# Will this change to a Trainium2 kernel pass its check?

The kernel runs 3 model parts in a row (sdxl, openelm, qwen317) on the 8 cores of one Trainium2 chip. It is written with Tile and Bass and kept as a source tree under src/, which a build step joins into one file. The check builds it, runs it in the instruction-level simulator with the race detector on, and compares the outputs with a reference. The source before the change passes.

## The change

~~~diff
--- a/src/openelm/plan.py
+++ b/src/openelm/plan.py
@@ -55,7 +55,7 @@
     *[use(f"o_h2T_all{half}", "x_e", [8, 192], "s_red1", ("o_ffn0", "q_in")[half], 1536 * half) for half in range(2)],
     use("o_part_all0", "x_a", [8, 384], "o_in", "o_red0"),
     use("o_part_all1", "x_d", [8, 384], "o_wo", "q_ffn"),
-    use("o_y_all0", "x_b", [8, 384], "q_in", "end"),
+    use("o_y_all0", "x_g", [8, 384], "q_in", "end"),
     use("o_y_all1", "x_e", [8, 384], "q_ffn", "end"),
 ]
 
--- a/src/schedule.py
+++ b/src/schedule.py
@@ -85,7 +85,8 @@
     resume(k, "s_red1")
     k.arena.set_banks(tr=(0, 1), mm=(2, 3, 6), bg=(4, 5), wide=(6, 3), acc=(7,), stat=(7,), warm=(7,))
     k.filler.add(ffn.background(k, 0, "bg"))
-    k.filler.take(5)
+    k.filler.take(4)
+    warm(k, 1)
     ffn.reduce(k, 1, y1)
     ffn.send_out(k, 1)
 def openelm(k):
@@ -103,19 +104,19 @@
     o_attn.attend(k)
     at(k, "o_wo")
     o_attn.project(k)
-    k.filler.drain()
+    k.filler.take(3)
     k.nc.gpsimd.memset(k.tile("s_y_all0")[:, 0, 0:1], 0.0)
-    ffn.send_parts(k, 0)
+    ffn.send_part(k, 0, 0)
     k.exchange.settle(2)
     warm(k, 2)
     resume(k, "o_ffn0")
     o_ffn.critical(k, 0, "mm")
-    k.exchange.settle(3)
+    k.filler.drain()
+    ffn.send_part(k, 0, 1)
+    k.exchange.settle(2)
     k.stream.gate(k.exchange.gates())
-    ffn.reduce(k, 0)
-    ffn.send_out(k, 0)
     k.filler.add(o_ffn.background(k, 1, "bg"))
-    k.filler.take(4)
+    k.filler.take(3)
     y1 = o_ffn.begin(k, 0, "wide")
     at(k, "o_red0")
     o_ffn.total(k, 0, y1)
@@ -123,13 +124,14 @@
     q_inputs.run(k, y1)
     k.exchange.settle()
     k.stream.gate(k.exchange.gates(early=True))
-    k.filler.drain()
-    o_ffn.send_parts(k, 1)
+    ffn.reduce(k, 0)
+    k.filler.take(3)
+    ffn.send_out(k, 0)
 def qwen(k):
     at(k, "q_ffn")
     k.arena.set_banks(tr=(0, 1), mm=(2, 3, 6, 7), bg=(4, 5), wide=(0, 1), warm=(4,))
     ffn.store(k, 0)
-    q_ffn.run(k, lambda: None, lambda: k.exchange.to_first("o_y_all0", k.tile("o_y0")[0:64]))
+    q_ffn.run(k, lambda: (k.filler.drain(), o_ffn.send_parts(k, 1)), lambda: k.exchange.to_first("o_y_all0", k.tile("o_y0")[0:64]))
     o_ffn.store(k, 0)
     y2 = q_ffn.begin(k)
     y1 = o_ffn.begin(k, 1, "bg")
--- a/src/sdxl/ffn.py
+++ b/src/sdxl/ffn.py
@@ -37,12 +37,13 @@
     firsts = [hidden(k, 1, half) for half in range(2)]
     parts = [(k.tile(f"s_part1{half}"), half, down(k, 1, half)) for half in range(2)]
     pipeline.mlp(k, banks, [k.whole(n) for n in dict.fromkeys(names)], k.tile("s_hid1"), [k.tile(f"s_act{n}") for n in range(5)], firsts, parts)
-    send_parts(k, 1)
+    for half in range(2):
+        send_part(k, 1, half)
     k.exchange.settle()
-def send_parts(k, par):
-    for half, name in enumerate((f"s_part_all{par}", f"s_part_all{par}:1")):
-        dst = k.tile(f"s_part_all{par}")[64 * half : 64 * half + 64, :, :]
-        k.exchange.scatter(name, k.tile(f"s_part{par}{half}")[:], "R (S q) j c -> S (j q) R c", dst=dst, critical=par == 1)
+def send_part(k, par, half):
+    name = (f"s_part_all{par}", f"s_part_all{par}:1")[half]
+    dst = k.tile(f"s_part_all{par}")[64 * half : 64 * half + 64, :, :]
+    k.exchange.scatter(name, k.tile(f"s_part{par}{half}")[:], "R (S q) j c -> S (j q) R c", dst=dst, critical=par == 1)
 def begin(k, par, group, more=True):
     ps, x2, row = k.bank(group, [P, cfg.QUARTER]), k.tile("s_x2"), bias_row(k, "sdxl_b_down")
     for jj in range(2):
--- a/src/sdxl/oproj.py
+++ b/src/sdxl/oproj.py
@@ -3,7 +3,7 @@
 from src.common.norms import layer_norm_pair
 from src.common.order import warm
 from src.common.rows import affine, halves, project, strides, turned
-from src.common.vectors import LISTS, column, turn
+from src.common.vectors import column
 from src.sdxl import config as cfg
 def row_banks(k):
     return [k.bank("row", [P, 320])[:] for _ in range(2)]
@@ -17,7 +17,7 @@
     for c, out in enumerate(outs):
         chain(nc, out, ((place[:, r % 2, c, :], got[:, r, :]) for r in range(8)), first=False)
     h2, h2T = k.tile("s_h2"), k.tile("s_h2T")
-    layer_norm_pair(k, halves(h2), outs, cfg.EPS, "s_ln2", lambda: warm(k, 3), lambda: [*map(lambda which: turn(k, which), LISTS), warm(k, 3)], True)
+    layer_norm_pair(k, halves(h2), outs, cfg.EPS, "s_ln2", lambda: warm(k, 3), lambda: warm(k, 6), True)
     for out, ps in zip(halves(x1), outs):
         nc.scalar.copy(out, ps)
     view, tmp = (lambda t: t[:].rearrange("p m (j i) -> p m j i", j=2)), k.tile("s_ln2_t")
--- a/src/sdxl/plan.py
+++ b/src/sdxl/plan.py
@@ -18,9 +18,9 @@
     region("vectors_rows", [128], BF16, "start", "s_oproj"),
     region("vectors3_rows", [384], BF16, "start", "s_oproj"),
     region("vectors5_rows", [640], BF16, "start", "s_oproj"),
-    region("vectors", [11], F32, "s_oproj", "q_in"),
-    region("vectors3", [15], F32, "s_oproj", "q_in"),
-    region("vectors5", [40], F32, "s_oproj", "s_ln3"),
+    region("vectors", [11], F32, "s_attn", "q_in"),
+    region("vectors3", [15], F32, "s_attn", "q_in"),
+    region("vectors5", [40], F32, "s_attn", "s_ln3"),
     region("bias_rows", [3, 1280], BF16, "start", "q_in"),
     region("group_sums", [3, 128], F32, "start", "end"),
     region("sums_tmp", [64], F32, "start", "start"),
@@ -39,7 +39,7 @@
     *[region(f"s_wcq{j}{part}", [2 + part, 1280], BF16, "start", "s_cq", ("s_attn", "s_oproj")[j * part]) for j in range(2) for part in range(2)],
     *[region(f"s_wco{j}{part}", [2 + part, 1280], BF16, "s_attn", "s_co", "s_oproj") for j in range(2) for part in range(2)],
     *[region(f"s_w{n}{j}", [5, 640], BF16, "s_oproj", "o_wo") for n in ("gate", "up") for j in range(2)],
-    *[region(f"s_wdown{n}", [3 - n, 1280], BF16, "s_cq", "o_wo", ("s_cq", "s_ffn1")[n]) for n in range(2)],
+    *[region(f"s_wdown{n}", [3 - n, 1280], BF16, "s_cq", "o_ffn0", ("s_cq", "s_ffn1")[n]) for n in range(2)],
 ]
 WORK = [
     *[region(f"s_xt{t}", [1280], BF16, "start", "s_ln1") for t in range(2)],
@@ -80,14 +80,14 @@
     *[region(f"s_h3T{n}", [10, 32 if n == "0" else 16], BF16, "s_ln3", "s_red1") for n in ("10", "11", "0")],
     *[region(f"s_act{n}", [256], BF16, "s_ffn1", "o_wo") for n in range(5)],
     region("s_hid1", [5, 256], BF16, "s_ffn1", "s_ffn1"),
-    region("s_hid0", [5, 256], BF16, "s_red1", "o_wo"),
+    region("s_hid0", [5, 256], BF16, "s_red1", "o_ffn0"),
     *[region(f"s_part1{half}", [4, 320], BF16, "s_ffn1", "o_qkv") for half in range(2)],
     *[region(f"s_part0{half}", [4, 320], BF16, "s_red1", "q_in") for half in range(2)],
     region("s_y1", [320], BF16, "s_red1", "o_red0"),
-    region("s_begun0", [320], F32, "s_ln3", "o_red0"),
+    region("s_begun0", [320], F32, "s_ln3", "q_in"),
     region("s_y0", [320], BF16, "o_ffn0", "q_ffn"),
 ]
-BUFFERS = [region(name, [n], BF16, "start", "end") for name, n in (("x_a", 3072), ("x_b", 3072), ("x_c", 2560), ("x_d", 3072), ("x_e", 3072), ("x_f", 2560))]
+BUFFERS = [region(name, [n], BF16, "start", "end") for name, n in (("x_a", 3072), ("x_b", 3072), ("x_c", 2560), ("x_d", 3072), ("x_e", 3072), ("x_f", 2560), ("x_g", 3072))]
 REGIONS = CONSTANTS + SMALL + WEIGHTS + WORK + BUFFERS
 USES = [
     use("s_kv_peer", "x_f", [1418], "start", "s_attn"),
@@ -96,7 +96,7 @@
     *[use(f"s_h3T_all1{half}", "x_d", [8, 160], "s_oproj", "s_ffn1", 1280 * half) for half in range(2)],
     use("s_h3T_all0", "x_c", [8, 320], "s_oproj", "o_wo"),
     use("s_part_all1", "x_a", [8, 320], "s_cq", "s_red1"),
-    use("s_part_all0", "x_b", [8, 320], "s_co", "o_red0"),
+    use("s_part_all0", "x_b", [8, 320], "s_co", "q_in"),
     use("s_y_all1", "x_f", [8, 320], "s_oproj", "o_attn"),
     use("s_y_all0", "x_f", [8, 320], "o_wo", "end"),
 ]
--- a/src/sdxl/selfattn.py
+++ b/src/sdxl/selfattn.py
@@ -1,4 +1,4 @@
-from src.common import pipeline
+from src.common import pipeline, vectors
 from src.common.core import ACT, ALU, BF16, P, X
 from src.common.order import warm
 from src.sdxl.qkv import keys, values
@@ -64,6 +64,8 @@
             mix(k, 2 * n - 1, outs)
         if n - 1 in LAST:
             finish(k, LAST[n - 1], outs)
+            for which in vectors.LISTS:
+                vectors.turn(k, which)
     lines(k, 0)
     mix(k, 8, outs)
     mix(k, 9, outs)
~~~

## Review

The diff reorders sends, reductions and drains in src/schedule.py and moves several regions between phases. This look reads lines 75 to 154 of src/schedule.py, where three of the diff's 13 hunks land. Which calls stand before and after each moved send, settle, gate and drain, and which phase does each at or resume name?

~~~text
$ cat -n src/schedule.py | sed -n '75,154p'
75	    ffn.norm_and_gather(k)
76	    resume(k, "s_ffn1")
77	    k.arena.set_banks(tr=(0, 1), mm=(4, 5, 2, 3), wide=(6,), stat=(7,), warm=(7,))
78	    o_load.rope(k)
79	    o_load.mask(k)
80	    q_inputs.place(k)
81	    ffn.keep(k, 0, ffn.begin(k, 0, "mm", more=False))
82	    y1 = ffn.begin(k, 1, "wide")
83	    warm(k, 7)
84	    ffn.critical(k, "mm")
85	    resume(k, "s_red1")
86	    k.arena.set_banks(tr=(0, 1), mm=(2, 3, 6), bg=(4, 5), wide=(6, 3), acc=(7,), stat=(7,), warm=(7,))
87	    k.filler.add(ffn.background(k, 0, "bg"))
88	    k.filler.take(5)
89	    ffn.reduce(k, 1, y1)
90	    ffn.send_out(k, 1)
91	def openelm(k):
92	    k.arena.now = AT["o_in"]
93	    o_load.pad(k)
94	    k.stream.pump()
95	    ffn.store(k, 1)
96	    k.nc.gpsimd.memset(k.tile("o_V")[:, :, :, 64:65], 1.0)
97	    o_inputs.run(k)
98	    at(k, "o_qkv")
99	    o_qkv.run(k)
100	    at(k, "o_kv")
101	    o_qkv.share_kv(k)
102	    resume(k, "o_attn", early=True)
103	    o_attn.attend(k)
104	    at(k, "o_wo")
105	    o_attn.project(k)
106	    k.filler.drain()
107	    k.nc.gpsimd.memset(k.tile("s_y_all0")[:, 0, 0:1], 0.0)
108	    ffn.send_parts(k, 0)
109	    k.exchange.settle(2)
110	    warm(k, 2)
111	    resume(k, "o_ffn0")
112	    o_ffn.critical(k, 0, "mm")
113	    k.exchange.settle(3)
114	    k.stream.gate(k.exchange.gates())
115	    ffn.reduce(k, 0)
116	    ffn.send_out(k, 0)
117	    k.filler.add(o_ffn.background(k, 1, "bg"))
118	    k.filler.take(4)
119	    y1 = o_ffn.begin(k, 0, "wide")
120	    at(k, "o_red0")
121	    o_ffn.total(k, 0, y1)
122	    at(k, "q_in")
123	    q_inputs.run(k, y1)
124	    k.exchange.settle()
125	    k.stream.gate(k.exchange.gates(early=True))
126	    k.filler.drain()
127	    o_ffn.send_parts(k, 1)
128	def qwen(k):
129	    at(k, "q_ffn")
130	    k.arena.set_banks(tr=(0, 1), mm=(2, 3, 6, 7), bg=(4, 5), wide=(0, 1), warm=(4,))
131	    ffn.store(k, 0)
132	    q_ffn.run(k, lambda: None, lambda: k.exchange.to_first("o_y_all0", k.tile("o_y0")[0:64]))
133	    o_ffn.store(k, 0)
134	    y2 = q_ffn.begin(k)
135	    y1 = o_ffn.begin(k, 1, "bg")
136	    o_ffn.total(k, 1, y1)
137	    k.nc.vector.tensor_copy(k.tile("o_y1")[0:64], y1)
138	    warm(k, 12)
139	    k.exchange.to_first("o_y_all1", k.tile("o_y1")[0:64])
140	    o_ffn.store(k, 1, "sa", behind=[*k.exchange.waits, *k.stream.sections])
141	    at(k, "q_out")
142	    q_ffn.finish(k, y2)
143	    q_ffn.store(k)
144	def run_all(tc, ins, outs):
145	    k = Core(tc, ins, outs)
146	    with tc.sbuf_pool(name="arena", bufs=1) as sbuf, tc.psum_pool(name="banks", bufs=1) as psum, tc.manual_schedule():
147	        k.arena = Arena(sbuf, psum, REGIONS + o_plan.REGIONS + q_plan.REGIONS, USES + o_plan.USES + q_plan.USES)
148	        loads = {**load.weights(k), **o_load.weights(k), **q_load.weights(k)}
149	        k.stream = Stream(k, [(name, loads[name]) for name in LOADS])
150	        k.exchange, k.filler, k.sems = Exchange(k), Filler(), Sems(k)
151	        sdxl(k)
152	        openelm(k)
153	        qwen(k)
154	        k.exchange.close()
~~~

Lines 106 to 127 of src/schedule.py show the old code settling counts 2 and 3 around o_ffn.critical before the reduce; the change moves the reduce into q_in after a bare settle. This look reads the exchange, reached from k.exchange.settle and scatter in the diff. In src/common/exchange.py, who increments each count, and what do settle, gates and to_first wait on?

~~~text
$ cat -n src/common/exchange.py | sed -n '1,80p'
1	from concourse import mybir
2	from concourse.replica_groups import get_cc_xor_peer_info
3	from src.common.core import CORES
4	GROUPS = [list(range(CORES))]
5	PIECES = {"s_op_all": 2, "s_part_all1": 2, "s_part_all0": 2, "q_part_all": 2}
6	class Exchange:
7	    def __init__(self, k):
8	        self.k, self.block, self.cc, self.sems, self.flying, self.sent, self.arrivals = k, None, None, {}, [], {}, []
9	        self.waits = []
10	    def open(self, sends):
11	        uses = self.k.arena.uses.values()
12	        names = [f"{u.name}:{n}" if n else u.name for u in uses for n in range(PIECES.get(u.name, 1))]
13	        tiles = [self.k.tile(n) for n in dict.fromkeys(u.buffer for u in uses)]
14	        self.block = self.k.tc.collective(replica_groups=GROUPS, shared_outs=[t[:] for t in tiles], sems=len(names) + sends)
15	        self.cc = self.block.__enter__()
16	        self.sems, self.local = dict(zip(names, self.cc.sems)), list(self.cc.sems[len(names) :])
17	    def settle(self, count=None):
18	        now, self.flying = (self.flying, []) if count is None else (self.flying[:count], self.flying[count:])
19	        for name, local, inc, src in now:
20	            assert self.k.arena.regions[name].last >= self.k.arena.now, f"{name} is gone, its packets may not be"
21	            self.sent[local] = self.cc.wait_inc(local, inc, acquire_for_writing=[src], block_collective=True)
22	            self.waits.append(self.sent[local].ins)
23	    def gates(self, early=False):
24	        waits, self.arrivals = self.arrivals, []
25	        sent = [self.sent.get(local, arrival) for local, arrival in waits]
26	        return sent, sent if early else [arrival for _, arrival in waits]
27	    def close(self):
28	        self.settle()
29	        assert not self.local, f"{len(self.local)} sends less than planned"
30	        self.block.__exit__(None, None, None)
31	    def _broadcast(self, name, src, dst, critical, **form):
32	        dst, local = self.k.tile(name)[:] if dst is None else dst, self.local.pop()
33	        inc = self.cc.remote_dma_broadcast_einops(dst, src, remote_sem=self.sems[name], local_sem=local, **form)
34	        self._announce(name, inc, local, self.k.nc.gpsimd.remote_dma_broadcast_local_sem_inc, src, dst, critical)
35	    def _announce(self, name, inc, local, local_inc, src, dst, critical=True):
36	        source = next(n for n, t in self.k.tiles.items() if t.tensor.name == src.tensor.name)
37	        self.flying.append((source, local, local_inc, src))
38	        arrival = self.cc.wait_inc(self.sems[name], inc, acquire=[dst])
39	        self.waits.append(arrival.ins)
40	        if critical:
41	            self.arrivals.append((local, arrival))
42	    def gather(self, name, src, pattern, dst=None, critical=True):
43	        self._broadcast(name, src, dst, critical, repeat=pattern)
44	    def scatter(self, name, src, pattern, dst=None, critical=True):
45	        self._broadcast(name, src, dst, critical, rearrange=pattern)
46	    def swap(self, name, src):
47	        dst, sem, local = self.k.tile(name)[:], self.sems[name], self.local.pop()
48	        for arm in self.k.tc.SwitchCoreId([mybir.EngineType.Pool], n=128):
49	            peer = get_cc_xor_peer_info(arm.logical, 1)
50	            engines = bin(peer.peer_dma_mask).count("1")
51	            self.cc.remote_dma(dst, src, remote_sem=sem, local_sem=local, pid=peer.peer_pid, routing_id=peer.peer_routing_id, dma_engine_mask=peer.peer_dma_mask)
52	        self._announce(name, engines, local, engines, src, dst)
53	    def to_first(self, name, src):
54	        dst, sem = self.k.tile(name)[0 : src.shape[0]], self.sems[name]
55	        for arm in self.k.tc.SwitchCoreId([mybir.EngineType.Pool], n=128):
56	            rank = arm.logical % CORES
57	            if rank:
58	                peer = get_cc_xor_peer_info(arm.logical, rank)
59	                self.cc.remote_dma(dst[:, rank, :], src, remote_sem=sem, pid=peer.peer_pid, routing_id=peer.peer_routing_id, dma_engine_mask=peer.peer_dma_mask)
60	            else:
61	                peers = [get_cc_xor_peer_info(arm.logical + r, r) for r in range(1, CORES)]
62	                self.k.nc.gpsimd.tensor_copy(dst[:, 0, :], src)
63	                self.cc.wait_inc(sem, sum(bin(p.peer_dma_mask).count("1") for p in peers), acquire=[dst])
~~~

Lines 17 to 22 of src/common/exchange.py show settle popping self.flying in send order and asserting the source region's last phase against arena.now; lines 23 to 26 collect arrivals of critical sends. Line 20 reads k.arena, and the diff alters region spans, so this look reads src/common/arena.py. How are regions placed, and what frees or refuses a tile?

~~~text
$ cat -n src/common/arena.py | sed -n '1,80p'
1	from concourse import mybir
2	from src.common.stages import ORDER
3	SBUF_BYTES = 191 * 1024
4	BANKS = 8
5	BANK_BYTES = 2048
6	SIZES = {mybir.dt.float32: 4, mybir.dt.bfloat16: 2}
7	class Region:
8	    def __init__(self, name, shape, dtype, first, last, load=None):
9	        self.name, self.shape, self.dtype, self.first, self.last, self.offset = name, shape, dtype, first, last, None
10	        self.load = first if load is None else load
11	        size = SIZES[dtype]
12	        for n in shape[1:]:
13	            size *= n
14	        self.bytes = -(-size // 32) * 32
15	    def meets(self, other):
16	        return self.first <= other.last and other.first <= self.last
17	class Use:
18	    def __init__(self, name, buffer, shape, first, last, at=0):
19	        self.name, self.buffer, self.shape, self.first, self.last, self.at, self.size = name, buffer, shape, first, last, at, 1
20	        for n in shape:
21	            self.size *= n
22	    def view(self, tile):
23	        dims = "abcd"[: len(self.shape)]
24	        sizes = dict(zip(dims, self.shape))
25	        return tile[:, self.at : self.at + self.size].rearrange(f"p ({' '.join(dims)}) -> p {' '.join(dims)}", **sizes)
26	    def meets(self, other):
27	        apart = self.at >= other.at + other.size or other.at >= self.at + self.size
28	        return self.buffer == other.buffer and not apart and self.first <= other.last and other.first <= self.last
29	WEIGHTS = [(1, 1), (1, 0.5), (0.5, 0.5), (2, 1), (1, 2), (0, 1), (1, 0), (0.25, 0.5), (0.5, 1)]
30	def pack(regions, capacity=SBUF_BYTES):
31	    for n, (a, b) in enumerate(WEIGHTS):
32	        try:
33	            return place(sorted(regions, key=lambda r: -(r.bytes**a) * (r.last - r.first + 1) ** b), capacity)
34	        except MemoryError as e:
35	            if n == len(WEIGHTS) - 1:
36	                raise e
37	def place(regions, capacity):
38	    placed = []
39	    for r in regions:
40	        busy = sorted((o.offset, o.offset + o.bytes) for o in placed if o.meets(r))
41	        at = 0
42	        for lo, hi in busy:
43	            if at + r.bytes <= lo:
44	                break
45	            at = max(at, hi)
46	        if at + r.bytes > capacity:
47	            raise MemoryError(f"no room for {r.name} ({r.bytes} bytes, stages {r.first} to {r.last}) at {at}")
48	        r.offset = at
49	        placed.append(r)
50	    return {r.name: r for r in regions}
51	class Arena:
52	    def __init__(self, sbuf, psum, regions, uses):
53	        self.sbuf, self.psum, self.regions, self.now, self.serial = sbuf, psum, pack(regions), 0, 0
54	        self.banks, self.turn, self.uses = {}, {}, {u.name: u for u in uses}
55	        for u in uses:
56	            for other in uses:
57	                assert u is other or not u.meets(other), f"{u.name} and {other.name} meet in {u.buffer}"
58	    def check(self, name):
59	        r = self.uses[name] if name in self.uses else self.regions[name]
60	        assert r.first <= self.now <= r.last, f"{name} is planned for {ORDER[r.first]} to {ORDER[r.last]}, not {ORDER[self.now]}"
61	    def tile(self, name):
62	        r = self.regions[name]
63	        return self.sbuf.tile(list(r.shape), r.dtype, name=name, offset=r.offset)
64	    def set_banks(self, **groups):
65	        self.banks, self.turn = groups, dict.fromkeys(groups, 0)
66	    def bank(self, group, shape, dtype=mybir.dt.float32):
67	        choice = self.banks[group]
68	        first = choice[self.turn[group] % len(choice)]
69	        self.turn[group] += 1
70	        self.serial += 1
71	        return self.psum.tile(list(shape), dtype, name=f"{group}_{self.serial}", offset=first * BANK_BYTES)
~~~

Lines 26 to 28 and 55 to 57 of src/common/arena.py show uses in one buffer being asserted apart by elements or by inclusive phases, lines 58 to 60 refusing a tile outside its phases, and line 47 raising MemoryError. The diff lengthens s_part_all0 in x_b to q_in. Which other uses lie in each buffer, and in what phases?

~~~text
$ grep -rnE 'use\(|ORDER =|ORDER\b.*\[|^AT |AT =|STAGES|LISTS|def warm|def resume|def at\(' src
src/sdxl/crossattn.py:11:    project(k, outs, ORDER, lambda n: h2T[:, n[1], 64 * n[0] : 64 * n[0] + 64], weight, cfg.SPLIT, between=lambda: ckv.turn(k, 0))
src/sdxl/plan.py:6:def use(name, buffer, shape, first, last, at=0):
src/sdxl/plan.py:93:    use("s_kv_peer", "x_f", [1418], "start", "s_attn"),
src/sdxl/plan.py:94:    use("s_op_all", "x_a", [8, 320], "start", "s_oproj"),
src/sdxl/plan.py:95:    use("s_ckv_all", "x_b", [8, 2, 160], "start", "s_cattn"),
src/sdxl/plan.py:96:    *[use(f"s_h3T_all1{half}", "x_d", [8, 160], "s_oproj", "s_ffn1", 1280 * half) for half in range(2)],
src/sdxl/plan.py:97:    use("s_h3T_all0", "x_c", [8, 320], "s_oproj", "o_wo"),
src/sdxl/plan.py:98:    use("s_part_all1", "x_a", [8, 320], "s_cq", "s_red1"),
src/sdxl/plan.py:99:    use("s_part_all0", "x_b", [8, 320], "s_co", "o_red0"),
src/sdxl/plan.py:100:    use("s_y_all1", "x_f", [8, 320], "s_oproj", "o_attn"),
src/sdxl/plan.py:101:    use("s_y_all0", "x_f", [8, 320], "o_wo", "end"),
src/sdxl/oproj.py:6:from src.common.vectors import LISTS, column, turn
src/sdxl/oproj.py:20:    layer_norm_pair(k, halves(h2), outs, cfg.EPS, "s_ln2", lambda: warm(k, 3), lambda: [*map(lambda which: turn(k, which), LISTS), warm(k, 3)], True)
src/sdxl/oproj.py:35:    project(k, outs, ORDER, lambda n: mT[:, n[1], 64 * n[0] : 64 * n[0] + 64], weight, cfg.SPLIT, bias="sdxl_b_co")
src/sdxl/oproj.py:38:ORDER = [(j, m) for m in range(5) for j in range(2)]
src/qwen317/plan.py:22:    use("q_hT_all", "x_c", [8, 256], "o_ffn0", "q_ffn"),
src/qwen317/plan.py:23:    use("q_part_all", "x_a", [8, 256], "q_in", "q_out"),
src/qwen317/plan.py:24:    use("q_y_all", "x_c", [8, 256], "q_out", "end"),
src/schedule.py:29:def at(k, stage):
src/schedule.py:32:def resume(k, stage, early=False, behind=None):
src/common/stages.py:1:ORDER = [
src/common/stages.py:5:AT = {name: n for n, name in enumerate(ORDER)}
src/common/arena.py:60:        assert r.first <= self.now <= r.last, f"{name} is planned for {ORDER[r.first]} to {ORDER[r.last]}, not {ORDER[self.now]}"
src/common/order.py:17:def warm(k, count, cols=512, ps=None):
src/common/vectors.py:3:LISTS = {
src/common/vectors.py:11:    return sum(rows for _, _, rows, _ in LISTS[which])
src/common/vectors.py:14:    for which, entries in LISTS.items():
src/common/vectors.py:22:    stride, rows, each = STRIDES[which], rows_of(which), LISTS[which][0][2]
src/common/vectors.py:33:    for other, _, rows, _ in LISTS[which]:
src/openelm/plan.py:54:    use("o_kvT_all", "x_d", [8, 96], "s_red1", "o_attn"),
src/openelm/plan.py:55:    *[use(f"o_h2T_all{half}", "x_e", [8, 192], "s_red1", ("o_ffn0", "q_in")[half], 1536 * half) for half in range(2)],
src/openelm/plan.py:56:    use("o_part_all0", "x_a", [8, 384], "o_in", "o_red0"),
src/openelm/plan.py:57:    use("o_part_all1", "x_d", [8, 384], "o_wo", "q_ffn"),
src/openelm/plan.py:58:    use("o_y_all0", "x_b", [8, 384], "q_in", "end"),
src/openelm/plan.py:59:    use("o_y_all1", "x_e", [8, 384], "q_ffn", "end"),
~~~

src/sdxl/plan.py:93-101, src/openelm/plan.py:54-59 and src/qwen317/plan.py:22-24 show no two uses that overlap in both elements and inclusive phases once o_y_all0 moves to x_g. But s_h3T_all0 ends at o_wo and the filler now drains in o_ffn0. From ffn.background in the diff, this look reads src/sdxl/ffn.py: which filler piece reads which tile, and what do reduce, send_out and store touch?

~~~text
$ cat -n src/sdxl/ffn.py | sed -n '1,80p'
1	from src.common import mlp, pipeline
2	from src.common.core import ACT, P
3	from src.common.linear import chain
4	from src.common.norms import layer_norm_pair
5	from src.common.order import warm
6	from src.common.rows import halves, strides, turned
7	from src.common.vectors import bias_row, column
8	from src.sdxl import config as cfg
9	def norm_and_gather(k):
10	    x2, h3 = k.tile("s_x2"), k.tile("s_h3")
11	    layer_norm_pair(k, halves(h3), halves(x2), cfg.EPS, "s_ln3", lambda: warm(k, 3), lambda: warm(k, 6))
12	    turn = turned(k, strides(h3, 5))[:].rearrange("p m (j h r q) -> p (m j) h r q", j=2, h=2, r=2)
13	    tmp = k.tile("s_ln3_t")
14	    view = lambda ap: ap.rearrange("p k (h q) -> p k h q", q=16)
15	    for name, halves_of in (("10", slice(0, 1)), ("11", slice(1, 2)), ("0", slice(0, 2))):
16	        own, par, n = k.tile(f"s_h3T{name}"), int(name[0]), 16 * (halves_of.stop - halves_of.start)
17	        gain, bias = (column(k, f"sdxl_{v}_m", "vectors5").unsqueeze(2).to_broadcast([P, 10, n]) for v in "gb")
18	        k.nc.vector.tensor_mul(view(tmp[:, :, 0:n]), turn[:, :, halves_of, par, :], view(gain))
19	        k.nc.vector.tensor_add(own[:], tmp[:, :, 0:n], bias)
20	        k.exchange.gather(f"s_h3T_all{name}", own[:].rearrange("p k n -> p (k n)"), "R p c -> S p R c", critical=par == 1)
21	    k.exchange.settle()
22	def hidden(k, par, half=None):
23	    hT = k.tile("s_h3T_all0" if half is None else f"s_h3T_all1{half}")
24	    lo, tokens = (0, 256) if half is None else (128 * half, 128)
25	    own = lambda t: t[..., lo : lo + tokens]
26	    rhs = lambda n: hT[:, :, 16 * n : 16 * n + 16] if half is not None else hT[:, :, n * 32 : (n + 1) * 32].rearrange("p r (h q) -> p h r q", h=2)
27	    weight = lambda i, n, cols: k.tile(f"s_w{('gate', 'up')[i]}{n % 2}")[:, n // 2, cols]
28	    acts, bias = [own(k.tile(f"s_act{n}")) for n in range(5)], tuple(column(k, f"sdxl_b_{n}") for n in ("gate", "up"))
29	    return k.tile(f"s_hid{par}")[:, :, lo : lo + tokens], tokens, cfg.KT, rhs, weight, range(0, cfg.HID, P), ACT.Gelu_apprx_tanh, acts, bias
30	def down(k, par, half):
31	    hid, part = k.tile(f"s_hid{par}"), k.tile(f"s_part{par}{half}")
32	    lhs = lambda mt: hid[:, mt, half * P : (half + 1) * P]
33	    rhs = lambda c, mt: k.tile(f"s_wdown{mt // 3}")[:, mt % 3, c * 320 : (c + 1) * 320]
34	    return [part[:, j, :] for j in range(4)], lhs, rhs, cfg.HT, cfg.QUARTER
35	def critical(k, banks):
36	    names = ["s_h3T_all10", "s_hid1", *(f"s_w{n}{j}" for n in ("gate", "up", "down") for j in range(2))]
37	    firsts = [hidden(k, 1, half) for half in range(2)]
38	    parts = [(k.tile(f"s_part1{half}"), half, down(k, 1, half)) for half in range(2)]
39	    pipeline.mlp(k, banks, [k.whole(n) for n in dict.fromkeys(names)], k.tile("s_hid1"), [k.tile(f"s_act{n}") for n in range(5)], firsts, parts)
40	    send_parts(k, 1)
41	    k.exchange.settle()
42	def send_parts(k, par):
43	    for half, name in enumerate((f"s_part_all{par}", f"s_part_all{par}:1")):
44	        dst = k.tile(f"s_part_all{par}")[64 * half : 64 * half + 64, :, :]
45	        k.exchange.scatter(name, k.tile(f"s_part{par}{half}")[:], "R (S q) j c -> S (j q) R c", dst=dst, critical=par == 1)
46	def begin(k, par, group, more=True):
47	    ps, x2, row = k.bank(group, [P, cfg.QUARTER]), k.tile("s_x2"), bias_row(k, "sdxl_b_down")
48	    for jj in range(2):
49	        k.nc.tensor.matmul(ps[:], k.spread[:, 2 * par + jj, :], x2[:, jj * 320 : (jj + 1) * 320], start=jj == 0, stop=False)
50	    for j4 in range(4):
51	        k.nc.tensor.matmul(ps[32 * j4 : 32 * j4 + 32, :], k.ones[0:1, 0:32], row[:, j4 * 320 : (j4 + 1) * 320], start=False, stop=not more)
52	    return ps
53	def keep(k, par, ps):
54	    k.nc.scalar.copy(k.tile(f"s_begun{par}")[:], ps[:])
55	def reduce(k, par, ps=None):
56	    got, y, begun = k.tile(f"s_part_all{par}"), k.tile(f"s_y{par}"), ps is not None
57	    ps = ps if begun else k.bank("wide", [P, cfg.QUARTER])
58	    chain(k.nc, ps[:], ((k.by_piece[:], got[:, r, :]) for r in range(8)), first=not begun)
59	    if begun:
60	        k.nc.vector.tensor_copy(y[:], ps[:])
61	    else:
62	        k.nc.vector.tensor_add(y[:], ps[:], k.tile(f"s_begun{par}")[:])
63	def send_out(k, par):
64	    k.exchange.to_first(f"s_y_all{par}", k.tile(f"s_y{par}")[:])
65	def store(k, par, engines="s"):
66	    every = k.tile(f"s_y_all{par}")
67	    rows = k.outs[0].rearrange("(h s q r) n -> r h q s n", h=2, s=8, r=2)
68	    for j4 in range(4):
69	        for half in range(2):
70	            at = 32 * j4 + 16 * half
71	            k.store(rows[par, half, :, :, j4 * 320 : (j4 + 1) * 320], every[at : at + 16, :, :], engines[half % len(engines)])
72	def background(k, par, banks):
73	    yield from mlp.hidden(k, banks, *hidden(k, par))
74	    for half in range(2):
75	        yield from mlp.down(k, banks, *down(k, par, half))
~~~

Lines 91 to 127 of src/schedule.py show o_ffn.background(k, 1) being added with take(4) and a drain in q_in, and the change moves the drain into q_ffn, while o_h2T_all1 is planned to q_in in src/openelm/plan.py:55. This look reads src/openelm/ffn.py, reached from o_ffn in the diff: which filler piece reads o_h2T_all1 or a weight, and how many pieces are there?

~~~text
$ cat -n src/openelm/ffn.py | sed -n '1,80p'
1	from src.common import mlp, pipeline
2	from src.common.core import ACT, P
3	from src.common.linear import chain
4	from src.openelm import config as cfg
5	def parts(k, half):
6	    hT, hid, part = k.tile(f"o_h2T_all{half}"), k.tile(f"o_hid{half}"), k.tile(f"o_part{half}")
7	    rhs = lambda n: hT[:, :, 16 * n : 16 * n + 16]
8	    weight = lambda i, n, cols: k.tile(f"o_w{('gate', 'up')[i]}{n % 4 // 2}")[:, n % 2, n // 4, cols]
9	    down = lambda c, mt: k.tile(f"o_wdown{mt // 2}")[:, mt % 2, cfg.PIECE * c : cfg.PIECE * (c + 1)]
10	    acts = [k.tile(f"o_act{n}") for n in range(4)]
11	    first = (hid, P, cfg.KT, rhs, weight, cfg.MTS, ACT.Silu, acts)
12	    return first, ([part[:, j, :] for j in range(4)], lambda mt: hid[:, mt, :], down, 4, cfg.PIECE)
13	def critical(k, half, banks):
14	    first, second = parts(k, half)
15	    reads = [k.whole(n) for n in (f"o_h2T_all{half}", f"o_hid{half}", *(f"o_w{n}{j}" for n in ("gate", "up", "down") for j in range(2)))]
16	    pipeline.mlp(k, banks, reads, first[0], first[7], [first], [(k.tile(f"o_part{half}"), 0, second)])
17	    send_parts(k, half)
18	def background(k, half, banks):
19	    first, second = parts(k, half)
20	    yield from mlp.hidden(k, banks, *first)
21	    yield from mlp.down(k, banks, *second)
22	def send_parts(k, half):
23	    part = k.tile(f"o_part{half}")
24	    k.exchange.scatter(f"o_part_all{half}", part[:], "R (S q) j c -> S (j q) R c", dst=k.tile(f"o_part_all{half}")[0:64, :, :], critical=half == 0)
25	def begin(k, half, group):
26	    ps = k.bank(group, [P, cfg.PIECE])[0:64]
27	    k.nc.tensor.matmul(ps, k.tile("o_pick")[:, half, :], k.tile("o_x1")[:], start=True, stop=False)
28	    return ps
29	def total(k, half, ps):
30	    got = k.tile(f"o_part_all{half}")
31	    chain(k.nc, ps, ((k.ident[0:64, 0:64], got[0:64, r, :]) for r in range(8)), first=False)
32	def store(k, half, engines="s", behind=()):
33	    every, rows = k.tile(f"o_y_all{half}"), k.outs[1].rearrange("(h s q) n -> h q s n", h=2, s=8)
34	    for j in range(4):
35	        k.store(rows[half, :, :, j * cfg.PIECE : (j + 1) * cfg.PIECE], every[16 * j : 16 * j + 16, :, :], engines[j % len(engines)], () if j else behind)
~~~

src/sdxl/ffn.py:22-34 shows hidden reading s_h3T_all0, gate, up and act tiles, all planned to o_wo, and down reading s_wdown and s_hid0, extended to o_ffn0; src/openelm/ffn.py:18-21 has the same form. Where in src/ are the take, drain, yield and bank group lines, so that the pieces can be counted?

~~~text
$ grep -rnE 'yield|filler|class Filler|def take|def drain|islice|next\(|set_banks|\.bank\(|critical\b.*range|HT = |MTS = |HID = |KT = |HT, |def tile|def whole|\bLAST\b' src
src/main.py:7:def tile_stack_sdxl_openelm_qwen317_kernel(tc, ins, outs):
src/sdxl/selfattn.py:6:LAST = {2: 0, 4: 1}
src/sdxl/selfattn.py:8:    nc, banks = k.nc, [k.bank("mm", [P, 512]) for _ in range(2)]
src/sdxl/selfattn.py:22:    p, pT, ps = k.tile(f"s_P{u % 4}"), k.tile(f"s_PT{u % 4}"), k.bank("tr", [P, 4, P], BF16)
src/sdxl/selfattn.py:38:    mix, ps = k.tile("s_mix"), k.bank("tr", [P, 3, P], BF16)
src/sdxl/selfattn.py:53:    outs = [k.bank("acc", [P, 5, 65]) for _ in range(2)]
src/sdxl/selfattn.py:65:        if n - 1 in LAST:
src/sdxl/selfattn.py:66:            finish(k, LAST[n - 1], outs)
src/sdxl/config.py:7:KT = WIDTH // 128
src/sdxl/config.py:8:SRC_KT = SRC_WIDTH // 128
src/sdxl/config.py:9:HID = HIDDEN // 8
src/sdxl/config.py:10:HT = HID // 128
src/sdxl/ckv.py:7:        ps = k.bank("tr", [P, 4, P], BF16)
src/sdxl/ckv.py:14:    ps = k.bank("mm", [P, 2, cfg.CK])
src/sdxl/ckv.py:28:    ps, lo = k.bank("tr", [P, 5, P], BF16), 5 * half
src/sdxl/crossattn.py:18:    view = k.bank("wide_row", [P, 2, 512])[:].rearrange("p a (m q) -> p (a m) q", q=P)
src/sdxl/crossattn.py:28:    nc, pc, pcT, tr = k.nc, k.tile("s_Pc"), k.tile("s_PcT"), k.bank("tr", [P, 5, P], BF16)
src/sdxl/crossattn.py:33:    nc, pcT, V, ps = k.nc, k.tile("s_PcT"), k.tile("s_Vc"), k.bank("acc", [P, 5, 65])
src/sdxl/ffn.py:34:    return [part[:, j, :] for j in range(4)], lhs, rhs, cfg.HT, cfg.QUARTER
src/sdxl/ffn.py:47:    ps, x2, row = k.bank(group, [P, cfg.QUARTER]), k.tile("s_x2"), bias_row(k, "sdxl_b_down")
src/sdxl/ffn.py:57:    ps = ps if begun else k.bank("wide", [P, cfg.QUARTER])
src/sdxl/ffn.py:73:    yield from mlp.hidden(k, banks, *hidden(k, par))
src/sdxl/ffn.py:75:        yield from mlp.down(k, banks, *down(k, par, half))
src/sdxl/load.py:17:def tiled(ap):
src/sdxl/qkv.py:17:        ps = k.bank("mm", [P, 256])
src/sdxl/qkv.py:25:        ps = k.bank("mm", [P, cfg.GROUP_COLS])
src/sdxl/ln1.py:18:        ps = k.bank("tr", [P, 256], BF16)
src/sdxl/oproj.py:9:    return [k.bank("row", [P, 320])[:] for _ in range(2)]
src/qwen317/config.py:3:KT = WIDTH // 128
src/qwen317/config.py:4:HID = HIDDEN // 8
src/qwen317/config.py:5:MTS = range(0, HID, 128)
src/qwen317/inputs.py:27:    rms_split(k, h, total, cfg.EPS, cfg.WIDTH, parts, "q_rms", copy=y, meanwhile=lambda: k.filler.take(1))
src/qwen317/ffn.py:31:    ps = k.bank("wide", [P, cfg.PIECE])
src/schedule.py:50:    k.arena.set_banks(tr=(0, 1, 6, 7), warm=(5,))
src/schedule.py:56:    k.arena.set_banks(tr=(0, 1), mm=(2, 3, 4, 5), acc=(6, 7), stat=(7,), row=(2, 3, 4, 5), wide_row=(2, 4), warm=(6,))
src/schedule.py:77:    k.arena.set_banks(tr=(0, 1), mm=(4, 5, 2, 3), wide=(6,), stat=(7,), warm=(7,))
src/schedule.py:86:    k.arena.set_banks(tr=(0, 1), mm=(2, 3, 6), bg=(4, 5), wide=(6, 3), acc=(7,), stat=(7,), warm=(7,))
src/schedule.py:87:    k.filler.add(ffn.background(k, 0, "bg"))
src/schedule.py:88:    k.filler.take(5)
src/schedule.py:106:    k.filler.drain()
(94 lines in all)
~~~

The listing was cut at 40 of 94 lines: it gave the bank groups (wide=(6, 3) at src/schedule.py:86) and a take(1) at src/qwen317/inputs.py:27, but no filler class or piece counts. The diff puts the drain and o_ffn.send_parts(k, 1) into q_ffn.run. In src/qwen317/ffn.py, where does run call its two lambdas, beside which sends, settles and gates?

~~~text
$ cat -n src/qwen317/ffn.py | sed -n '1,50p'
1	from src.common import pipeline
2	from src.common.core import ACT, P
3	from src.common.linear import chain
4	from src.qwen317 import config as cfg
5	from src.qwen317.inputs import residual
6	def weight(k, which, n, cols):
7	    j, m = (n % 4, n // 4) if n < 12 else (4, n - 12) if n < 15 else (5, 0)
8	    return k.tile(f"q_w{('gate', 'up')[which]}{j}")[:, m, cols]
9	TURNS = [[0, 4, 8], [1, 5, 9], [2, 6, 10], [3, 7, 11], [12, 13, 14, 15]]
10	def run(k, between, loaded):
11	    hT, hid = k.tile("q_hT_all"), k.tile("q_hid")
12	    rhs = lambda n: hT[:, :, 16 * n : 16 * n + 16]
13	    acts = [k.tile(f"q_act{n}") for n in range(6)]
14	    tiles = lambda name: [k.tile(f"q_w{name}{j}") for j in range(6)]
15	    first = (hid, P, cfg.KT, rhs, lambda i, n, cols: weight(k, i, n, cols), cfg.MTS, ACT.Silu, acts)
16	    pipeline.gates(k, "mm", [k.whole("q_hT_all"), *tiles("gate")], first, TURNS)
17	    between()
18	    parts, downs = [], [k.tile(f"q_wdown{n}{mt}") for n in range(2) for mt in range(6)]
19	    for n in range(2):
20	        part = k.tile(f"q_part{n}")
21	        down = lambda c, mt, n=n: downs[6 * n + mt][:, 512 * c : 512 * c + 512]
22	        parts.append((part, ([part[:, c, :] for c in range(2)], lambda mt: hid[:, mt, :], down, len(cfg.MTS), 512)))
23	    pipeline.ups(k, "mm", [k.whole("q_hT_all"), hid, *tiles("up"), *downs], first, TURNS, parts, 2)
24	    k.nc.gpsimd.tensor_copy(k.tile("q_loaded")[0:1, :], hT[0:1, 0, 0:1])
25	    k.nc.gpsimd.tensor_copy(k.tile("q_loaded")[0:1, :], downs[-1][0:1, 0:1])
26	    loaded()
27	    for n, name in enumerate(("q_part_all", "q_part_all:1")):
28	        src = k.tile(f"q_part{n}")[:].rearrange("p c n -> p (c n)").rearrange("p (j n) -> p j n", n=cfg.PIECE)
29	        k.exchange.scatter(name, src, "R (S q) j c -> S (j q) R c", dst=k.tile("q_part_all")[64 * n : 64 * n + 64, :, :])
30	def begin(k):
31	    ps = k.bank("wide", [P, cfg.PIECE])
32	    residual(k, ps)
33	    return ps
34	def finish(k, ps):
35	    nc, got, y = k.nc, k.tile("q_part_all"), k.tile("q_y")
36	    chain(nc, ps[:], ((k.ident[:], got[:, r, :]) for r in range(8)), first=False)
37	    nc.vector.tensor_copy(y[:], ps[:])
38	    k.exchange.to_first("q_y_all", y[:])
39	def store(k):
40	    every, rows = k.tile("q_y_all"), k.outs[2].rearrange("(s q) n -> q s n", s=8)
41	    for j in range(8):
42	        k.store(rows[:, :, j * cfg.PIECE : (j + 1) * cfg.PIECE], every[16 * j : 16 * j + 16, :, :], "sa"[j % 2])
~~~

src/qwen317/ffn.py:17 puts the first lambda between gates and ups, and :26 puts the second after two gpsimd copies, so o_h2T_all1 and the down weights may be touched in q_ffn. Whether half 0 of s_part0 is whole at the new send_part(k, 0, 0) depends on piece counts. Where are all filler calls and yields in src/, and how does k.tile cache or check?

~~~text
$ grep -rnE 'yield|filler|class Filler|def take|def drain|islice|next\(|arena\.check|HID = |HIDDEN = |MTS = |"o_(wdown|hid|act|part|h2T|w)|f"o_(wdown|hid|act|part|w)|def tile\(' src
src/sdxl/config.py:3:HIDDEN = 5120
src/sdxl/config.py:9:HID = HIDDEN // 8
src/sdxl/plan.py:41:    *[region(f"s_w{n}{j}", [5, 640], BF16, "s_oproj", "o_wo") for n in ("gate", "up") for j in range(2)],
src/sdxl/plan.py:42:    *[region(f"s_wdown{n}", [3 - n, 1280], BF16, "s_cq", "o_wo", ("s_cq", "s_ffn1")[n]) for n in range(2)],
src/sdxl/plan.py:81:    *[region(f"s_act{n}", [256], BF16, "s_ffn1", "o_wo") for n in range(5)],
src/sdxl/plan.py:83:    region("s_hid0", [5, 256], BF16, "s_red1", "o_wo"),
src/sdxl/plan.py:97:    use("s_h3T_all0", "x_c", [8, 320], "s_oproj", "o_wo"),
src/sdxl/plan.py:101:    use("s_y_all0", "x_f", [8, 320], "o_wo", "end"),
src/sdxl/ffn.py:73:    yield from mlp.hidden(k, banks, *hidden(k, par))
src/sdxl/ffn.py:75:        yield from mlp.down(k, banks, *down(k, par, half))
src/qwen317/config.py:2:HIDDEN = 6144
src/qwen317/config.py:4:HID = HIDDEN // 8
src/qwen317/config.py:5:MTS = range(0, HID, 128)
src/qwen317/inputs.py:27:    rms_split(k, h, total, cfg.EPS, cfg.WIDTH, parts, "q_rms", copy=y, meanwhile=lambda: k.filler.take(1))
src/schedule.py:26:    "o_wq0", "o_wq1", "o_wkv", "o_wo0", "o_wo1", "o_wo2", *[f"o_w{n}{c}" for n in ("gate", "up", "down") for c in range(2)],
src/schedule.py:87:    k.filler.add(ffn.background(k, 0, "bg"))
src/schedule.py:88:    k.filler.take(5)
src/schedule.py:104:    at(k, "o_wo")
src/schedule.py:106:    k.filler.drain()
src/schedule.py:117:    k.filler.add(o_ffn.background(k, 1, "bg"))
src/schedule.py:118:    k.filler.take(4)
src/schedule.py:126:    k.filler.drain()
src/schedule.py:150:        k.exchange, k.filler, k.sems = Exchange(k), Filler(), Sems(k)
src/common/stages.py:3:    "s_red1", "o_in", "o_qkv", "o_kv", "o_attn", "o_wo", "o_ffn0", "o_red0", "q_in", "q_ffn", "q_out", "end",
src/common/arena.py:61:    def tile(self, name):
src/common/core.py:13:    def tile(self, name):
src/common/core.py:14:        self.arena.check(name)
src/common/core.py:22:        self.arena.check(name)
src/common/mlp.py:11:        yield
src/common/mlp.py:19:        yield
src/common/mlp.py:25:        yield
src/common/order.py:3:class Filler:
src/common/order.py:8:    def take(self, units):
src/common/order.py:11:                next(self.queue[0])
src/common/order.py:15:    def drain(self):
src/common/exchange.py:36:        source = next(n for n, t in self.k.tiles.items() if t.tensor.name == src.tensor.name)
src/common/pipeline.py:10:    def take(self):
src/openelm/config.py:4:HIDDEN = 3584
src/openelm/config.py:7:HID = HIDDEN // 8
src/openelm/config.py:8:MTS = [0, 128, 256, 320]
(92 lines in all)
~~~

The printed calls of k.filler are src/schedule.py:87-88, 106, 117-118, 126 and src/qwen317/inputs.py:27, though 40 of 92 lines were shown; src/common/core.py:14 checks the phase at each k.tile. The yields are at src/common/mlp.py:11, 19 and 25. This look follows them: how many pieces do hidden and down give, and which k.tile calls sit in each?

~~~text
$ cat -n src/common/mlp.py | sed -n '1,40p'
1	from src.common.core import ALU, P
2	from src.common.linear import chain
3	def hidden(k, banks, hid, tokens, kts, rhs, weight, mts, act, acts, bias=None):
4	    nc = k.nc
5	    for mt, at in enumerate(mts):
6	        gate, kw = k.bank(banks, [P, tokens]), {}
7	        chain(nc, gate[:], ((weight(0, n, slice(at, at + P)), rhs(n)) for n in range(kts)))
8	        if bias is not None:
9	            kw["bias"] = bias[0][:, mt : mt + 1]
10	        nc.scalar.activation(acts[mt][:], gate[:], act, **kw)
11	        yield
12	    for mt, at in enumerate(mts):
13	        up = k.bank(banks, [P, tokens])
14	        chain(nc, up[:], ((weight(1, n, slice(at, at + P)), rhs(n)) for n in range(kts)))
15	        if bias is None:
16	            nc.vector.tensor_mul(hid[:, mt, :], up[:], acts[mt][:])
17	        else:
18	            nc.vector.scalar_tensor_tensor(out=hid[:, mt, :], in0=up[:], scalar=bias[1][:, mt : mt + 1], in1=acts[mt][:], op0=ALU.add, op1=ALU.mult)
19	        yield
20	def down(k, banks, outs, lhs, rhs, mts, cols, engines="av"):
21	    for c, out in enumerate(outs):
22	        ps = k.bank(banks, [P, cols])
23	        chain(k.nc, ps[:], ((lhs(mt), rhs(c, mt)) for mt in range(mts)))
24	        k.copy(engines[c % len(engines)], out, ps[:])
25	        yield
~~~

src/common/mlp.py gives hidden two yields per mt, and down one per output: with five mts in range(0, cfg.HID, P) that is 10 hidden and 4 plus 4 down pieces for SDXL; with four MTS, 8 and 4 for OpenELM. Hazards: half 0 unfinished at its send, OpenELM weights gone in q_ffn. Which takes and region ends stand in src/openelm?

~~~text
$ grep -rnE 'filler|\.take\(|region\(.*(gate|down|up|hid|act|part|o_y|x1)' src/openelm
src/openelm/inputs.py:21:    rms_split(k, h[:], ps[:], cfg.EPS, cfg.WIDTH, [(k.sums[32], slice(0, cfg.PIECE))], "o_rms1", k.tile("o_row_g_a")[:], meanwhile=lambda: k.filler.take(1))
src/openelm/attn.py:22:    k.filler.take(1)
src/openelm/attn.py:34:    k.filler.take(1)
src/openelm/attn.py:50:    rms_split(k, h2[:], out[:], cfg.EPS, cfg.WIDTH, [(k.sums[32], slice(0, cfg.PIECE))], "o_rms2", k.tile("o_row_g_m")[:], meanwhile=lambda: k.filler.take(1))
src/openelm/plan.py:19:    *[region(f"o_wgate{c}", [2, 3, 448], BF16, "s_red1", "q_ffn") for c in range(2)],
src/openelm/plan.py:20:    *[region(f"o_wup{c}", [2, 3, 448], BF16, "o_kv", "q_ffn", "o_attn") for c in range(2)],
src/openelm/plan.py:21:    *[region(f"o_wdown{n}", [2, 1536], BF16, "o_in", "q_ffn", ("o_attn", "o_ffn0")[n]) for n in range(2)],
src/openelm/plan.py:43:    region("o_x1", [384], F32, "o_wo", "q_ffn"),
src/openelm/plan.py:44:    *[region(f"o_act{n}", [128], BF16, "o_ffn0", "q_ffn") for n in range(4)],
src/openelm/plan.py:45:    region("o_hid0", [4, 128], BF16, "o_ffn0", "o_ffn0"),
src/openelm/plan.py:46:    region("o_hid1", [4, 128], BF16, "o_ffn0", "q_ffn"),
src/openelm/plan.py:47:    region("o_part0", [4, 384], BF16, "o_ffn0", "o_red0"),
src/openelm/plan.py:48:    region("o_part1", [4, 384], BF16, "o_ffn0", "q_out"),
src/openelm/plan.py:49:    region("o_y0", [384], BF16, "o_red0", "q_out"),
src/openelm/plan.py:50:    region("o_y1", [384], BF16, "q_ffn", "end"),
src/openelm/qkv.py:18:    k.filler.take(1)
src/openelm/qkv.py:44:    k.filler.take(2)
src/openelm/qkv.py:50:    k.filler.take(1)
~~~

src/openelm/plan.py:19-21 and 44-48 carry the OpenELM weights, acts and o_hid1 to q_ffn, and o_part1 to q_out; the listed takes add up to eight if each runs once. x_g gets no broadcast on other cores. From k.tile at src/common/core.py:13: does k.store read on core 0 alone, and are tiles cached?

~~~text
$ cat -n src/common/core.py | sed -n '1,70p'
1	from concourse import mybir
2	from src.common.order import after
3	BF16, F32 = mybir.dt.bfloat16, mybir.dt.float32
4	ACT = mybir.ActivationFunctionType
5	ALU = mybir.AluOpType
6	X = mybir.AxisListType.X
7	P = 128
8	CORES = 8
9	class Core:
10	    def __init__(self, tc, ins, outs):
11	        self.tc, self.nc, self.ins, self.outs = tc, tc.nc, ins, outs
12	        self.tiles = {}
13	    def tile(self, name):
14	        self.arena.check(name)
15	        use = self.arena.uses.get(name)
16	        if use:
17	            return use.view(self.tile(use.buffer))
18	        if name not in self.tiles:
19	            self.tiles[name] = self.arena.tile(name)
20	        return self.tiles[name]
21	    def whole(self, name):
22	        self.arena.check(name)
23	        return self.tile(self.arena.uses[name].buffer if name in self.arena.uses else name)
24	    def bank(self, group, shape, dtype=F32):
25	        return self.arena.bank(group, shape, dtype)
26	    def find_index(self):
27	        self.pid, self.pool_pid, self.act_pid = (e.partition_id() for e in (self.nc.sync, self.nc.gpsimd, self.nc.scalar))
28	    def store(self, out, in_, engine="s", behind=()):
29	        queue, pid = {"s": (self.nc.sync, self.pid), "a": (self.nc.scalar, self.act_pid)}[engine]
30	        made = queue.dma_start(out=out, in_=in_, cond=pid == 0)
31	        for inst in behind:
32	            after(self.tc, made.ins, inst, "seen early, or the exit waits for it")
33	    def copy(self, engine, out, in_):
34	        return (self.nc.scalar.copy if engine == "a" else self.nc.vector.tensor_copy)(out, in_)
~~~

src/common/core.py:30 issues every k.store with cond pid == 0, and :18-20 caches tiles, so x_g is not stored from other cores. Still open: the packing total with x_g and the longer regions, the PSUM banks used in q_inputs.run, and vectors.turn inside selfattn. Does the changed kernel pass?

## Verdict

1. The change delays the SDXL reduction to q_in, sends the two halves of s_part0 at separate points, finishes OpenELM background work in q_ffn and moves o_y_all0 to x_g.
2. Half 0: mlp.py gives 10 hidden and 8 down pieces. Takes of 4, 3 and eight listed in src/openelm, if each runs once, make 15. Half 0 needs 14, so it is likely whole at its send; hidden ends by o_wo.
3. Old x_b ended s_part_all0 at o_red0 before o_y_all0. Now it lasts to q_in and o_y_all0 lies in x_g; the printed uses pass arena.py:26-28.
4. src/openelm/plan.py:19-21, 44-48 keep late pieces' tiles to q_ffn. Late reads of o_h2T_all1 use the tile fetched at the first piece; o_y_all1 packets follow o_part1, which depends on those reads.
5. settle(2) in o_ffn0 likely takes s_part00 and o_part0, leaving s_part01 for the settle in q_in; src/sdxl/plan.py keeps it there.
6. In exchange.py:53-63 core 0 announces the peers' s_y0 with a wait_inc that acquires dst. The peers need core 0's s_part halves, sent earlier, so no cycle appears. to_first passes no local_sem, and core 0 sends q_part later in the trace.
7. Open: SBUF packing (arena.py:47), banks in q_inputs.run, and vectors.turn in selfattn. Packing weighs most; it likely fits.

Forecast: passes.

## The check

~~~text
tile_stack_sdxl_openelm_qwen317.py: 37 modules, 1696 lines
Relative error of output 0 in the simulator: 5.028e-03
Relative error of output 1 in the simulator: 6.243e-03
Relative error of output 2 in the simulator: 7.350e-03
1 passed
~~~

## What the pass rests on

The check passed, so the hazards left open did not fire. The choice that seems to carry most weight is x_g for o_y_all0, since s_part_all0 in x_b is read in q_in. In lib/concourse/tile.py, where are remote_dma and wait_inc defined, and does a sender wait for anything on the receiving core?

~~~text
$ grep -rnE 'def (remote_dma|remote_dma_broadcast_einops|wait_inc|collective)|shared_outs|block_collective|acquire_for_writing|other cores|peer' lib/concourse/tile.py
(library or docs, not printed)
~~~

The grep pointed to lib/concourse/tile.py, with the rules of a block at lines 600 to 668 and wait_inc at 727 to 806. Its hits mention entry waits and earlier accesses, but not yet whether a later send waits for the receiver. This look reads 600 to 668: what guards a receiving buffer against a send inside the block?

~~~text
$ cat -n lib/concourse/tile.py | sed -n '600,668p'
(library or docs, not printed)
~~~

Lines 600 to 668 of lib/concourse/tile.py give rules of the block; the same grep also hit wait_inc, from line 727 on. This look reads the latter: which later instructions wait for an announced arrival, so that an order between cores might survive with o_y_all0 back in x_b?

~~~text
$ cat -n lib/concourse/tile.py | sed -n '727,806p'
(library or docs, not printed)
~~~

lib/concourse/tile.py says that data readiness is declared through acquire= or acquire_for_writing= of wait_inc, that a buffer named in acquire= is not read or written later on this core until the arrivals are in, and that with block_collective=True the same collective's later sends are held until the count is reached. Does putting o_y_all0 back in x_b, from q_ffn so that the phase assertion holds, lose the order?

The change reads s_part_all0 in x_b during q_in and therefore puts o_y_all0 in x_g. With o_y_all0 in x_b from q_ffn, the phases do not meet, so the assertion at src/common/arena.py:57 allows it. The q_hT send of core 0 precedes its reduce, so another core can likely reach to_first for o_y_all0 without any signal that core 0 has finished reading s_part_all0. Its remote write into x_b of core 0 should then race with those matmul reads, and the race detector should name a RaceCondition.

~~~diff
--- a/src/openelm/plan.py
+++ b/src/openelm/plan.py
@@ -55,7 +55,7 @@
     *[use(f"o_h2T_all{half}", "x_e", [8, 192], "s_red1", ("o_ffn0", "q_in")[half], 1536 * half) for half in range(2)],
     use("o_part_all0", "x_a", [8, 384], "o_in", "o_red0"),
     use("o_part_all1", "x_d", [8, 384], "o_wo", "q_ffn"),
-    use("o_y_all0", "x_g", [8, 384], "q_in", "end"),
+    use("o_y_all0", "x_b", [8, 384], "q_ffn", "end"),
     use("o_y_all1", "x_e", [8, 384], "q_ffn", "end"),
 ]
 
~~~

The build likely succeeds, and the run likely ends with a RaceCondition on x_b of core 0, between a remote write of o_y_all0 and the matmul reads of s_part_all0 in reduce.

~~~text
tile_stack_sdxl_openelm_qwen317.py: 37 modules, 1696 lines
E   concourse.bass_interp.WorkerRaceCondition: Worker process crashed during simulation: 1 (exit code 1)
E   Worker 1 raised bass_rust.RaceCondition: Multi-core race on x_b_142: prior op issued by core 0, current op issued by core 3 (detected on core 0)
E   WRITE(x_b_142) without proper synchronization with prior op READ(x_b_142) which is core 0 PE instruction #2202, but this WRITE is only synchronized with core 0 PE instructions through #2192.
E   Prior Instruction I-2755 :  PE Matmult out=[dt.float32@wide_157_2750_set:[[320, 128], [1, 320]]] in=[dt.bfloat16@x_b_142_set+1280:[[3072, 128], [1, 320]], dt.bfloat16@by_piece_133_set:[[128, 128], [1, 128]]] start_tensor_calc=False stop_tensor_calc=False tile_size=(128, 128) tile_position=(0, 0) ldweights=False  layer=timed_kernel
E   Current Instruction I-3384 :  PL RemoteDMAHostgenTriggerAnt wait:S[monotonic_255]>=R[Pool_monotonic_255_cnt] out=[dt.bfloat16@x_b_142_set+1152:[[3072, 64], [1, 384]]] in=[dt.bfloat16@o_y0_2709_set:[[384, 64], [1, 384]]] local_sem_update=SyncUpdate(sync_type='semaphore', id=183, ant_name='DMAHOSTGEN3_88', update_mode='sem-add-imm', update_value=16, update_reg=None) dma_engine_masks=[65535] alu_ops=[0] n_srcs=[1] n_dsts=[1] dst_core_ids=[4] dst_routing_ids=[0] dst_write_sems=[134] dst_write_sem_names=['collective_18_88'] src_core_ids=[256] src_read_sems=[256] src_read_sem_names=['']  layer=timed_kernel
E   Prior READ AP: PhysicalAccessPattern(ap=[[3072, 128], [1, 320]], offset=1280, dtype=dt.bfloat16, dynamic_ap_info=None, memref='x_b_142', memsetref='x_b_142_set', shape_register=None, bass_ap=None)
E   Current WRITE AP: PhysicalAccessPattern(ap=[[3072, 64], [1, 384]], offset=1152, dtype=dt.bfloat16, dynamic_ap_info=None, memref='x_b_142', memsetref='x_b_142_set', shape_register=None, bass_ap=None)
E   Shadow view of prior READ:567
E   Shadow view of current WRITE:2018
E   Prior Instruction Traceback:
E     File "test_sim_stack_sdxl_openelm_qwen317.py", line 1161, in test_tile_stack_sdxl_openelm_qwen317
E       _rtest()
E     File "test_sim_stack_sdxl_openelm_qwen317.py", line 867, in test_tile_stack_sdxl_openelm_qwen317
E       _ret = tile_stack_sdxl_openelm_qwen317_kernel(tc, ins, outs)
E     File "src/main.py:8, in tile_stack_sdxl_openelm_qwen317_kernel
E       schedule__run_all(tc, ins, outs)
E     File "src/schedule.py:154, in schedule__run_all
E       schedule__openelm(k)
E     File "src/schedule.py:127, in schedule__openelm
E       sdxl_ffn__reduce(k, 0)
E     File "src/sdxl/ffn.py:59, in sdxl_ffn__reduce
E       common_linear__chain(k.nc, ps[:], ((k.by_piece[:], got[:, r, :]) for r in range(8)), first=not begun)
E     File "src/common/linear.py:4, in common_linear__chain
E       made = nc.tensor.matmul(out, lhsT, rhs, start=first and n == 0, stop=n == len(pairs) - 1)
E   Current Instruction Traceback:
E     File "test_sim_stack_sdxl_openelm_qwen317.py", line 1161, in test_tile_stack_sdxl_openelm_qwen317
E       _rtest()
E     File "test_sim_stack_sdxl_openelm_qwen317.py", line 867, in test_tile_stack_sdxl_openelm_qwen317
E       _ret = tile_stack_sdxl_openelm_qwen317_kernel(tc, ins, outs)
E     File "src/main.py:8, in tile_stack_sdxl_openelm_qwen317_kernel
E       schedule__run_all(tc, ins, outs)
E     File "src/schedule.py:155, in schedule__run_all
E       schedule__qwen(k)
E     File "src/schedule.py:134, in schedule__qwen
E       qwen317_ffn__run(k, lambda: (k.filler.drain(), openelm_ffn__send_parts(k, 1)), lambda: k.exchange.to_first("o_y_all0", k.tile("o_y0")[0:64]))
E     File "src/qwen317/ffn.py:26, in qwen317_ffn__run
E       loaded()
E     File "src/schedule.py:134, in <lambda>
E       qwen317_ffn__run(k, lambda: (k.filler.drain(), openelm_ffn__send_parts(k, 1)), lambda: k.exchange.to_first("o_y_all0", k.tile("o_y0")[0:64]))
E     File "src/common/exchange.py:59, in to_first
E       self.cc.remote_dma(dst[:, rank, :], src, remote_sem=sem, pid=peer.peer_pid, routing_id=peer.peer_routing_id, dma_engine_mask=peer.peer_dma_mask)
E     File "concourse/tile.py", line 1128, in remote_dma
1 failed
~~~

## Why

The change traces `ffn.reduce(k, 0)` in `src/schedule.py` after `q_inputs.run`, so core 0's reads of `s_part_all0` in `x_b` come later, and `src/openelm/plan.py` places `o_y_all0` in `x_g`; this version passed. The second run differs only in putting `o_y_all0` back in `x_b`, from `q_ffn`, and it raised RaceCondition: core 3's `to_first` write (`src/common/exchange.py:59`) met core 0's PE read in `reduce`, #2202, but was synchronized with PE only through #2192. That bears out the separate buffer. The runs do not isolate which signal ordered the write before the change, nor the piece counts, packing or PSUM banks.

In the versions checked, remote writes of `o_y_all0` passed in `x_b` with `reduce` traced before `q_inputs.run`, or in `x_g` with it after, and raced in `x_b` with it after.

Read before the verdict: src/schedule.py:75-154, src/common/exchange.py:1-80, src/common/arena.py:1-80, src/sdxl/ffn.py:1-80, src/openelm/ffn.py:1-80, src/qwen317/ffn.py:1-50, src/common/mlp.py:1-40, src/common/core.py:1-70.
